# Will this change to a Trainium2 kernel pass its check?

The kernel runs 3 model parts in a row (internlm, longf, tinymoe) on the 8 cores of one Trainium2 chip. It is written with Tile and Bass and kept as a source tree under src/, which a build step joins into one file. The check builds it, runs it in the instruction-level simulator with the race detector on, and compares the outputs with a reference. The source before the change passes.

## The change

~~~diff
--- a/src/longf/handover.py
+++ b/src/longf/handover.py
@@ -20,8 +20,13 @@
         g.wait_ge(getattr(s, f"x2r{l}"), X_IN)
     l, lo = divmod(LOCAL_TOKEN[me], 128)
     g.tensor_copy(t.lown, t.lx[:, l, :, lo : lo + 64]).then_inc(s.xl, 1)
-def out_sp(k, arm):
-    k.nc.sync.wait_ge(*((k.s.pc, 2) if rank(arm) < MATES else (k.s.yb0, 2)))
+def part_out_sp(k, _):
+    k.nc.sync.wait_ge(k.s.pc, 2)
+def halo_out_sp(k, _):
+    k.nc.sync.wait_ge(k.s.ld, 1)
+    k.nc.sync.wait_ge(k.s.la, 1)
+def out_sp(k, _):
+    k.nc.sync.wait_ge(k.s.yb0, 2)
 def sent_sp(k):
     k.nc.sync.wait_ge(k.s.x2s, X_OUT)
     k.nc.sync.wait_ge(k.s.x2hs, HALO)
--- a/src/longf/mlp.py
+++ b/src/longf/mlp.py
@@ -22,7 +22,7 @@
         me = rank(arm)
         own = (t.xg[:, me % MATES].rearrange("p c h t -> p (c h t)"), t.x1T.rearrange("p c h t -> p (c h t)"), 0)
         send_all(g, arm, {peer: [own] for peer in order(me)[::2]}, s.x4r, s.x4s)
-def out_sp(k):
+def out_sp(k, _):
     k.nc.sync.wait_ge(k.s.xv, 1)
 def up_pe(k, q):
     pe, t, s, acc = k.nc.tensor, k.t, k.s, k.bank[ROWS[q]]
--- a/src/longf/parts.py
+++ b/src/longf/parts.py
@@ -17,7 +17,7 @@
         rows = slice(64 * (peer % 2), 64 * (peer % 2) + 64)
         moves[peer] = [(t.got2[64 * h : 64 * h + 64, me % MATES], t.part2[rows, tile, HALF * h : HALF * h + HALF], 64 * h) for h in range(2)]
     send_all(g, arm, moves, getattr(s, f"x4b{me % MATES}"), s.x4bs)
-def out_sp(k):
+def out_sp(k, _):
     k.nc.sync.wait_ge(k.s.dc, 2)
 def summed(k):
     return k.bank[6][:, 0:HALF]
--- a/src/longf/plan.py
+++ b/src/longf/plan.py
@@ -38,7 +38,7 @@
 def load_rows(k, name, lo=0, hi=6):
     dst, source = {"wo2": (k.t.wo2, "w_o"), "wu": (k.t.wu, "w_up"), "wd": (k.t.wd, "w_down")}[name]
     src = k.ins["longf_" + source].rearrange("(c p) n -> p c n", p=128)
-    if lo == 0:
+    if name not in k.stream.numbers:
         k.stream.book(name, 6)
     for c in range(lo, hi):
         k.stream.start(k.stream.numbers[name][c], dst[:, c], src[:, c], SHORT)
--- a/src/longf/scatter.py
+++ b/src/longf/scatter.py
@@ -8,6 +8,6 @@
         heads, lo = [(h, HEADS * (me % MATES) + h) for h in range(HEADS)], LOCAL_TOKEN[peer]
         moves[peer] = [(t.mixo[64 * (n % 2) : 64 * (n % 2) + 64, n // 2], t.lmix[:, h, lo : lo + 64], 64 * (n % 2)) for h, n in heads]
     send_all(g, arm, moves, getattr(s, f"x3r{me % MATES}"), s.x3s)
-def out_sp(k):
+def out_sp(k, _):
     k.nc.sync.wait_ge(k.s.me, FIRST_UNIT + UNITS)
 
--- a/src/order/experts.py
+++ b/src/order/experts.py
@@ -4,8 +4,7 @@
 from src.tinymoe import down, enter, experts, plan, reduce
 def sp(k):
     k.stream.window = 4
-    plan.load_parts(k, 7, 3, 6)
-    plan.load_pieces(k, 8, 15)
+    plan.load_pieces(k, 9, 15)
 def pe(k):
     enter.spread_pe(k)
     warm.pe(k, 2, 1)
--- a/src/order/longf.py
+++ b/src/order/longf.py
@@ -1,32 +1,20 @@
-from src.common import stream
-from src.common.routes import IDS, rank
+from src.common.routes import IDS
 from src.internlm import gather
 from src.internlm import output as first
-from src.internlm.config import MATES
 from src.longf import attend, handover, plan, scatter
 from src.tinymoe import gates
 from src.tinymoe import plan as mplan
 def sp(k):
     k.stream.window = 2
     small = plan.small(k) + mplan.small(k)
-    for c in range(10):
+    for c in range(12):
         plan.load_rows(k, *(("wo2", c, c + 1) if c < 6 else ("wu", c - 6, c - 5)))
-        for part in small[c : c + 1] if c < 7 else small[2 * c - 7 : 2 * c - 5]:
+        for part in small[c : c + 1] if c < 11 else small[c:]:
             k.stream.start(*part)
-    k.stream.book("piece1", 6)
-    for arm in k.nc.sync.switch_core_id(n=IDS):
-        k.stream.window = 2
-        plan.load_rows(k, "wu", 4, 6)
-        mplan.load_parts(k, 1, 0, 2 if rank(arm) < MATES else 4)
-        handover.out_sp(k, arm)
-        k.stream.window = stream.RING
-        if rank(arm) < MATES:
-            mplan.load_parts(k, 1, 2, 4)
-    mplan.load_parts(k, 1, 4, 6)
-    plan.load_rows(k, "wd")
-    mplan.load_parts(k, 2, 0, 2)
-    k.stream.window = 2
-    mplan.load_parts(k, 2, 2, 3)
+    mplan.run(k, *(
+        [(1, 0, 2), handover.part_out_sp, "full", (1, 2, 6), ("wd", 0, 6), "slow", (2, 0, 1)],
+        [(1, 0, 1), handover.halo_out_sp, "full", (1, 1, 6), handover.out_sp, ("wd", 0, 6), (2, 0, 6), (3, 0, 2), "slow", (3, 2, 4)],
+    ))
 def pe(k):
     fill = [(b, lo, lo + 4) for b in range(4) for lo in (0, 4)]
     steps = {"s": attend.scores_pe, "t": attend.turn_pe, "o": attend.mix_pe}
--- a/src/order/mlp.py
+++ b/src/order/mlp.py
@@ -1,4 +1,4 @@
-from src.common import stream, warm
+from src.common import warm
 from src.common.routes import IDS, rank
 from src.internlm import deliver
 from src.internlm import output as first
@@ -8,17 +8,13 @@
 from src.tinymoe import plan as mplan
 from src.tinymoe.config import SOURCES
 def sp(k):
-    load = mplan.load_parts
-    for pause, full, slow in (
-        (scatter.out_sp, [(2, 3, 6), (3, 0, 3)], [(3, 3, 4)]),
-        (mlp.out_sp, [(3, 4, 6), (4, 0, 6), (5, 0, 6)], [(6, 0, 3)]),
-        (parts.out_sp, [(6, 3, 6)], [(7, 0, 3)]),
-    ):
-        pause(k)
-        for k.stream.window, todo in ((stream.RING, full), (2, slow)):
-            for part in todo:
-                load(k, *part)
-    enter.sent_sp(k, (0, 1, 2))
+    mix, rows, part = scatter.out_sp, mlp.out_sp, parts.out_sp
+    mplan.run(k, *(
+        [mix, "full", (2, 1, 6), (3, 0, 4), "slow", (3, 4, 5), rows, "full", (3, 5, 6), (4, 0, 6), (5, 0, 6), (6, 0, 6), "slow", (7, 0, 2),
+         part, "full", (7, 2, 6), (8, 0, 2), "slow", (8, 2, 3), enter.sent_sp, "full", (8, 3, 6)],
+        [mix, "full", (3, 4, 6), (4, 0, 6), "slow", (5, 0, 1), rows, "full", (5, 1, 6), (6, 0, 6), (7, 0, 5), "slow", (7, 5, 6), (8, 0, 1),
+         part, "full", (8, 1, 6)],
+    ))
 def pe(k):
     output.begin_pe(k)
     first.rest_begin_pe(k, False)
@@ -54,7 +50,7 @@
             enter.spread_scale_pe(k)
         if rank(arm) < MATES:
             deliver.pe(k)
-        warm.pe(k, 14 if rank(arm) < MATES else 6, 5)
+        warm.pe(k, 6, 5)
 def act(k):
     output.act(k)
     k.nc.scalar.preload_act_table_set("gelu_apprx_tanh_and_others")
--- a/src/tinymoe/enter.py
+++ b/src/tinymoe/enter.py
@@ -41,10 +41,9 @@
     k.nc.vector.wait_ge(k.s.hw, 1)
     k.nc.vector.wait_ge(k.s.hp, 2)
     k.nc.vector.tensor_tensor(k.t.hown, k.t.picked, scales(k).unsqueeze(1).to_broadcast([64, CHUNKS, ROWS]), ALU.mult).then_inc(k.s.hw, 1)
-def sent_sp(k, cores):
-    for arm in k.nc.sync.switch_core_id(n=IDS):
-        if rank(arm) in cores:
-            k.nc.sync.wait_ge(k.s.hw, 2)
+def sent_sp(k, me):
+    if me < SOURCES:
+        k.nc.sync.wait_ge(k.s.hw, 2)
 def send(k, arm):
     g, t, s, me = k.nc.gpsimd, k.t, k.s, rank(arm)
     if me < SOURCES:
--- a/src/tinymoe/plan.py
+++ b/src/tinymoe/plan.py
@@ -1,9 +1,11 @@
 from src.common.arena import LAST, R1, R2, R4, SLOTS
-from src.common.stream import SHORT
+from src.common.routes import IDS, rank
+from src.common.stream import RING, SHORT
 from src.common.types import BF, F32
-from src.internlm.config import MIX_OUT, PART_OUT, TILES, UNITS
+from src.internlm.config import MATES, MIX_OUT, PART_OUT, TILES, UNITS
 from src.internlm.norm import there
 from src.longf.config import X_OUT
+from src.longf.plan import load_rows
 from src.tinymoe.config import CHUNKS, PIECES
 PLACES = {
     "h": (R1 + 41600, (128, 3, 12, 32), BF), "y2": (R2 + 28288, (96, 1536), BF), "part": (R2 + 3712, (128, 12, 96), BF),
@@ -48,4 +50,22 @@
 def load_pieces(k, lo, hi):
     for j in range(lo, hi):
         load_parts(k, j, 0, CHUNKS)
+def run(k, *halves):
+    for j in dict.fromkeys(j for half in halves for j, *_ in (step for step in half if isinstance(step, tuple))):
+        if isinstance(j, int) and f"piece{j}" not in k.stream.numbers:
+            k.stream.book(f"piece{j}", len(parts_of(k, j)))
+        elif not isinstance(j, int) and j not in k.stream.numbers:
+            k.stream.book(j, 6)
+    window = k.stream.window
+    for arm in k.nc.sync.switch_core_id(n=IDS):
+        k.stream.window = window
+        for step in halves[rank(arm) // MATES]:
+            if step == "full":
+                k.stream.window = RING
+            elif step == "slow":
+                k.stream.window = 2
+            elif isinstance(step, tuple):
+                (load_parts if isinstance(step[0], int) else load_rows)(k, *step)
+            else:
+                step(k, rank(arm))
 
~~~

## Review

The change reorders the stream of weight loads per half of the cores. Question: how does src/tinymoe/plan.py place and book pieces, and what does each load wait for?

~~~text
$ cat -n src/tinymoe/plan.py | sed -n '1,60p'
1	from src.common.arena import LAST, R1, R2, R4, SLOTS
2	from src.common.stream import SHORT
3	from src.common.types import BF, F32
4	from src.internlm.config import MIX_OUT, PART_OUT, TILES, UNITS
5	from src.internlm.norm import there
6	from src.longf.config import X_OUT
7	from src.tinymoe.config import CHUNKS, PIECES
8	PLACES = {
9	    "h": (R1 + 41600, (128, 3, 12, 32), BF), "y2": (R2 + 28288, (96, 1536), BF), "part": (R2 + 3712, (128, 12, 96), BF),
10	    "sg": (R2 + 19072, (128, 2, 4, 96), F32), "hid3": (R2 + 12928, (128, 2, 4, 96), BF),
11	    "got": (R4, (128, 8, 96), BF), "goth": (R4 + 1536, (64, 8, 96), BF), "gm": (R4 + 6400, (128, 12), BF), "gt": (R4 + 6432, (96, 5), BF),
12	    "gtf": (R4 + 6464, (96, 5), F32), "gb": (R4 + 6496, (128, 5, 96), F32), "xn": (R4 + 8416, (128, 384), BF), "hown": (R4 + 9184, (64, 12, 32), BF), "hx": (R2 + 32128, (64, 3, 12, 32), BF),
13	    "tb": (R4 + 9952, (96, 192), BF), "onesf": (LAST, (64, 64), F32), "pickr": (LAST + 256, (64, 32), F32), "picked": (LAST + 384, (64, 12, 32), BF), "diag": (R2 + 19072, (96, 5, 96), BF),
14	    **{f"piece{j}": (SLOTS[j % len(SLOTS)], (128, 4, 1536) if kind == "down" else (128, 12, 512), BF) for j, (kind, _) in enumerate(PIECES)},
15	}
16	LOCAL = "gp gq rq xs hp hw hr hs mg mu sl sb hd dw yy pd pa sm su".split()
17	REMOTE = [*(f"x5r{r}" for r in range(3)), "x6r0", "x6r1", "x7r"]
18	SENT = ["x5s", "x6s", "x7s"]
19	EARLY = 9
20	def room(k, j):
21	    s = k.s
22	    if j >= len(SLOTS):
23	        return [(s.mg, 1), (s.mu, 1), (s.mg, 2)][j - len(SLOTS) : j - len(SLOTS) + 1]
24	    zone_a = [(s.tx, 2 * TILES), (s.sq, there(TILES - 1)), (s.acc, TILES)]
25	    units = [(s.pv, UNITS)]
26	    sends = [(s.nt, 2), (s.x1s, MIX_OUT), (s.x1ps, PART_OUT), (s.x2s, X_OUT)]
27	    return [[(s.tx, 6), (s.sq, 9)], [], zone_a, zone_a, units, units, [(s.lo, 1)], [(s.oo, 3)], [(s.oo, 3)], [(s.up, 3)], [(s.dn, 2), (s.yp, 2)], sends][j]
28	def small(k):
29	    parts = [(k.t.gt, k.ins["tinymoe_gates"][:]), (k.t.gm, k.ins["tinymoe_g_m"].rearrange("(p c) -> p c", c=CHUNKS))]
30	    return [(*k.stream.book(name, 1), *part) for name, part in zip(("gates", "gm"), parts)]
31	def parts_of(k, j):
32	    kind, e = PIECES[j]
33	    dst, src = getattr(k.t, f"piece{j}"), k.ins["tinymoe_w_" + kind][e]
34	    if kind == "down":
35	        src, step = src.rearrange("(f p) n -> p f n", p=128), 1
36	    else:
37	        src, step = src.rearrange("(p c) n -> p c n", c=CHUNKS), 2 if j < EARLY else 4
38	    return [(dst[:, c : c + step], src[:, c : c + step]) for c in range(0, dst.shape[1], step)]
39	def load_parts(k, j, lo, hi):
40	    name, parts = f"piece{j}", parts_of(k, j)
41	    if lo == 0:
42	        for sem, value in room(k, j):
43	            k.nc.sync.wait_ge(sem, value)
44	        if name not in k.stream.numbers:
45	            k.stream.book(name, len(parts))
46	    for n, part in list(zip(k.stream.numbers[name], parts))[lo:hi]:
47	        k.stream.start(n, *part, SHORT if j < EARLY else None)
48	def load_pieces(k, lo, hi):
49	    for j in range(lo, hi):
50	        load_parts(k, j, 0, CHUNKS)
~~~

The file places piece j at SLOTS[j % len(SLOTS)] (line 14) and waits for room(k, j) only when lo == 0 (lines 41-43); booking happens after the room wait. Next question: how does the stream number, window and start transfers?

~~~text
$ cat -n src/common/stream.py | sed -n '1,70p'
1	from math import prod
2	RING, SHORT, BIG = 16, 1024, 2**15
3	class Stream:
4	    def __init__(self, nc, tc):
5	        self.nc, self.ring = nc, [tc.alloc_semaphore(f"ring{n}") for n in range(RING)]
6	        self.numbers, self.next, self.window, self.big = {}, 0, RING, set()
7	    def book(self, name, count):
8	        assert name not in self.numbers, name
9	        self.numbers[name] = range(self.next, self.next + count)
10	        self.next += count
11	        return self.numbers[name]
12	    def start(self, n, dst, src, cut=None):
13	        if n >= RING:
14	            self.there(self.nc.sync, n - RING)
15	        if prod(dst.shape) >= BIG:
16	            earlier = sorted(m for m in self.big if m < n)
17	            if self.window < RING and len(earlier) >= self.window:
18	                self.there(self.nc.sync, earlier[-self.window])
19	            self.big.add(n)
20	        self.nc.sync.dma_start(dst, src, max_dma_last_dim=cut).then_inc(self.ring[n % RING], 16)
21	    def load(self, name, *parts, cut=None):
22	        for n, (dst, src) in zip(self.book(name, len(parts)), parts):
23	            self.start(n, dst, src, cut)
24	    def wait(self, engine, *names):
25	        for name in names:
26	            for part in range(len(self.numbers[name])):
27	                self.wait_part(engine, name, part)
28	    def wait_part(self, engine, name, part):
29	        self.there(engine, self.numbers[name][part])
30	    def there(self, engine, n):
31	        engine.wait_ge(self.ring[n % RING], 16 * (n // RING + 1))
~~~

The placement lines of src/tinymoe/plan.py name SLOTS, R1, R2 and R4 from src/common/arena.py without showing their values. Next question: what offsets do the slots have, and which regions do they overlap?

~~~text
$ cat -n src/common/arena.py | sed -n '1,70p'
1	from src.common.types import BF, F32
2	CONST = 16512
3	R1 = CONST + 3136
4	R2 = R1 + 43904
5	R4 = R2 + 41504
6	A = R4 + 10336
7	PIECE = 12288
8	B = A + 3 * PIECE
9	C = B + 38912
10	LAST = C + 3 * PIECE
11	assert LAST + 1152 <= 229344
12	SLOTS = [A, B, A + PIECE, A + 2 * PIECE, R1 + 1664, R1 + 13952, C, B + PIECE, B + 2 * PIECE, C + PIECE, C + 2 * PIECE, R1 + 26240]
13	BANKS = {
14	    0: "x transposed (chunks 0..7); scores of units 6, 7 and 8; scores of longf units 12, 15; longf output, down and the sum of its parts; expert sum",
15	    1: "x transposed (chunks 8..15); q/k transposed of tile 4; scores of unit 8; weights of unit 9; internlm output, the last tile for longf, tile 0 and the rest; longf down; expert sum",
16	    2: "q/k/v, even tiles; scores of unit 9; longf k of the second tile; weights of odd longf units; longf up; y0 turned back; expert sum",
17	    3: "q/k/v, odd tiles; internlm output for longf; scores of unit 9; longf q/v of the second tile; mix of odd longf units; longf up; y0 of tile 0 turned back; gate, even",
18	    4: "q/k transposed of tiles 0..3, weights of a unit transposed; x1 transposed; norms; up, even",
19	    5: "scores, even units; internlm output for longf; longf k of the first tile; longf up; gate, odd; added slices",
20	    6: "scores, odd units; internlm output for longf; longf q/v of the first tile; longf down; up, odd",
21	    7: "mix of a unit; gates of the expert layer; longf down; rows of the expert layer (5 and 6 too); expert sum",
22	}
23	class Places:
24	    def __init__(self, tensors):
25	        self.tensors, self.used = tensors, set()
26	    def __getattr__(self, name):
27	        self.used.add(name)
28	        return self.tensors[name]
29	def place(nc, places):
30	    return Places({n: nc.alloc_sbuf_tensor_at(n, list(shape), dtype, offset=at)[:] for n, (at, shape, dtype) in places.items()})
31	def banks(nc):
32	    every = nc.alloc_psum_tensor("banks", [128, 8, 512], F32)
33	    return [every[:, b] for b in range(8)], [every[:, b].bitcast(BF) for b in range(8)], every[:]
~~~

Lines 13-14 of src/common/stream.py make transfer n wait for n-16, and src/common/arena.py line 12 gives the slots. Hazards: early piece 1 rows at B, wd, pieces 2 and 3 on live bytes, ring order, new waits, import cycle. Who touches ld, la, pc, yb0, hw?

~~~text
$ grep -rnE '\bs\.(ld|la|pc|yb0|hw)\b|"[a-z0-9 ]*\b(ld|la|pc|yb0)\b[a-z0-9 ]*"' src
src/tinymoe/enter.py:36:    k.nc.tensor.wait_ge(k.s.hw, 2)
src/tinymoe/enter.py:39:    k.nc.vector.tensor_copy(k.t.picked.rearrange("p c t -> p (c t)"), k.bank[7][0:64, 0 : ROWS * CHUNKS]).then_inc(k.s.hw, 1)
src/tinymoe/enter.py:41:    k.nc.vector.wait_ge(k.s.hw, 1)
src/tinymoe/enter.py:43:    k.nc.vector.tensor_tensor(k.t.hown, k.t.picked, scales(k).unsqueeze(1).to_broadcast([64, CHUNKS, ROWS]), ALU.mult).then_inc(k.s.hw, 1)
src/tinymoe/enter.py:47:            k.nc.sync.wait_ge(k.s.hw, 2)
src/tinymoe/enter.py:51:        g.wait_ge(s.hw, 2)
src/internlm/output.py:25:    k.nc.vector.tensor_copy(k.t.pf[:, j, 0:2].rearrange("p b t -> p (b t)"), k.bank[bank][:, 0:256]).then_inc(k.s.pc, 1)
src/internlm/output.py:28:    k.nc.vector.tensor_copy(k.t.yT[:, j, 0:2].rearrange("p b t -> p (b t)"), k.bank[bank][:, 0:256]).then_inc(k.s.yb0, 1)
src/internlm/output.py:33:        for sem, value in ((s.te, UNITS), (s.pc, 2), (s.yb0, 2)):
src/internlm/plan.py:19:LOCAL = "idl con sq tx xe acc rp ra ve kt ke sc mx ex rc nm nw pt te pv me pp pc ob yb0 oo ys yp nt nv".split()
src/internlm/gather.py:17:    k.nc.gpsimd.wait_ge(k.s.pc, j + 1)
src/order/attention.py:90:    attend.scores_pe(k, 9, [(s.pc, 1)])
src/order/attention.py:101:    lproject.pe(k, 0, 0, (s.yb0, 2))
src/order/attention.py:116:    output.next_pe(k, 0, 5, [(s.pc, 1)])
src/order/attention.py:124:    lproject.pe(k, 0, 1, (s.yb0, 1))
src/longf/handover.py:7:    g.wait_ge(s.yb0, j + 1)
src/longf/handover.py:13:    g.wait_ge(s.ld, n)
src/longf/handover.py:14:    g.wait_ge(s.la, n)
src/longf/handover.py:24:    k.nc.sync.wait_ge(*((k.s.pc, 2) if rank(arm) < MATES else (k.s.yb0, 2)))
src/longf/project.py:36:    dve.tensor_scalar(t.q[0:64, 1, here], acc[0:64, 128:256], SCALE, None, ALU.mult).then_inc(k.s.ld, 1)
src/longf/project.py:41:    a.copy(t.vv[:, l], acc[:, 128:320]).then_inc(k.s.la, 1)
src/longf/plan.py:17:LOCAL = "lk lq ld la xl wj lo st pr rs ct xb xf xt xv up ge dn dc dd zz yb".split()
src/longf/attend.py:12:        free = [(k.s.ld, 2), (k.s.la, 2), (k.s.con, RANKED)]
~~~

The slot offsets in line 12 of src/common/arena.py mean nothing without the neighbours, and the semaphore list named src/internlm/plan.py. Question: what lies in B and C before, and how are the ring numbers begun?

~~~text
$ cat -n src/internlm/plan.py | sed -n '1,70p'
1	from src.common.arena import A, B, C, PIECE, R1, R4
2	from src.common.routes import IDS, rank
3	from src.common.types import BF, F32
4	from src.internlm.config import CHUNKS, FIRST, HEAD_CHUNKS, MATES, OWN, TILES, columns_of, tile_of
5	W = B + PIECE
6	PLACES = {
7	    "gain": (R1, (128, 16), BF), "cs": (R1 + 32, (128, 2, 5, 64), BF), "ssq": (R1 + 1312, (128, 8), F32), "rms": (R1 + 1344, (128, 8), F32),
8	    "lnv": (R1 + 1376, (128, 8), F32), "stat": (R1 + 1408, (128, 16, 4), F32), "rot": (R1 + 1664, (128, 2, 4, 3, 64), F32),
9	    "qk": (R1 + 7808, (128, 2, 3, 128), BF), "qkT": (R1 + 9344, (128, 3, 640), BF), "v": (R1 + 13184, (128, 5, 128), BF), "hT": (R1 + 14464, (128, 2, 16, 128), BF),
10	    "p": (R1 + 22656, (128, 2, 640), BF), "pn": (R1 + 25216, (128, 2, 640), BF), "pT": (R1 + 27776, (128, 2, 640), BF),
11	    "mine": (R1 + 30336, (128, 5, 256), BF), "xo": (R1 + 32896, (128, 2, 512), BF), "xo0": (R1 + 34944, (64, 512), BF),
12	    "yT": (R1 + 36992, (128, 2, 4, 128), BF), "yT0": (R1 + 39040, (128, 4, 64), BF), "yn": (R1 + 39552, (128, 2, 512), BF), "yn0": (R1 + 38528, (64, 512), BF),
13	    "junk": (R4, (128, 2048), BF),
14	    "x": (A, (128, 5, 2048), BF), "wq": (A + 20480, (128, 16, 256), BF), "wk": (A + 28672, (128, 16, 128), BF), "wv": (A + 32768, (128, 16, 128), BF),
15	    "wo": (W, (128, 8, 512), BF), "mixT": (W + 8192, (128, 5, 4, 2, 128), BF),
16	    "pf": (B + 3 * PIECE, (128, 2, 4, 128), BF), "pr": (R4 + 4096, (128, 2, 4, 128), BF), "pf0": (R1 + 35968, (128, 4, 64), BF), "pr0": (R1 + 36480, (128, 4, 64), BF),
17	    "own": (C + 34560, (128, 2, 2, 128), F32), "own0": (R1 + 26240, (128, 4, 64), F32),
18	}
19	LOCAL = "idl con sq tx xe acc rp ra ve kt ke sc mx ex rc nm nw pt te pv me pp pc ob yb0 oo ys yp nt nv".split()
20	REMOTE = [*(f"x1t{n}" for n in range(5)), *(f"x1p{n}" for n in range(4)), "y0r"]
21	SENT = ["x1s", "x1ps", "y0s"]
22	def rows_of_x(k, i):
23	    return k.t.x[:, i], k.ins["internlm_x"][128 * i : 128 * i + 128, :]
24	def load(k):
25	    t, ins, load = k.t, k.ins, k.stream.load
26	    by_chunk = lambda n: ins["internlm_" + n].rearrange("(p c) n -> p c n", c=CHUNKS)
27	    half = lambda dst, n, h: (dst[:, 8 * h : 8 * h + 8], by_chunk(n)[:, 8 * h : 8 * h + 8])
28	    load("x0", rows_of_x(k, 0))
29	    load("gain", (t.gain, ins["internlm_g_a"].rearrange("(p c) -> p c", c=CHUNKS)))
30	    numbers = {w: k.stream.book(w, 2) for w in ("wk", "wv")}
31	    for h in range(2):
32	        for w in ("wk", "wv"):
33	            k.stream.start(numbers[w][h], *half(getattr(t, w), "w_" + w[1], h))
34	        if h == 0:
35	            load("x1", rows_of_x(k, 1))
36	    load("wq", half(t.wq, "w_q", 0), half(t.wq, "w_q", 1))
37	    load("x2", rows_of_x(k, 2))
38	    by_tile = lambda n: ins["internlm_" + n].rearrange("(i p) e -> p i e", p=128)
39	    load("turn", (t.cs[:, 0], by_tile("cos")), (t.cs[:, 1], by_tile("sin")))
40	def load_more(k):
41	    for i in range(3, TILES):
42	        k.stream.load(f"x{i}", rows_of_x(k, i))
43	def load_output(k):
44	    t, x = k.t, k.ins["internlm_x"]
45	    numbers = k.stream.book("xo", 4), k.stream.book("wo", 4)
46	    for arm in k.nc.sync.switch_core_id(n=IDS):
47	        die = rank(arm) // MATES
48	        rows = x[128 * tile_of(die, 0) : 128 * tile_of(die, OWN)].rearrange("(j p) n -> p j n", j=OWN)
49	        w = k.ins["internlm_w_o"].rearrange("(d c p) n -> d p c n", c=HEAD_CHUNKS, p=128)[die]
50	        own, own0, weights = [], [], []
51	        for lo, to, n in columns_of(rank(arm)):
52	            own.append((t.xo[:, :, to : to + n], rows[:, :, lo : lo + n]))
53	            own0.append((t.xo0[:, to : to + n], x[FIRST * die : FIRST * die + FIRST, lo : lo + n]))
54	            weights += [(t.wo[:, c : c + 4, to : to + n], w[:, c : c + 4, lo : lo + n]) for c in range(0, HEAD_CHUNKS, 4)]
55	        for j, part in zip((*numbers[0], *numbers[1]), (*own, *own0, *weights)):
56	            k.stream.start(j, *part)
~~~

The change alters load_rows in src/longf/plan.py and adds an import of this plan into src/tinymoe/plan.py. Question: where are wo2, wu and wd, what does this plan import, and what books the small transfers and the row loads?

~~~text
$ cat -n src/longf/plan.py | sed -n '1,60p'
1	from src.common.arena import C, R2
2	from src.common.stream import SHORT
3	from src.common.types import BF, F32
4	from src.longf.config import B_3, B_K, B_Q, B_V, HALF, QUARTER
5	PLACES = {
6	    "q": (R2, (128, 2, 256), BF), "kk": (R2 + 1024, (128, 2, 384), BF), "vv": (R2 + 2560, (128, 3, 192), BF),
7	    "lx": (R2 + 3712, (128, 2, 6, 128), BF), "p2": (R2 + 6784, (128, 2, 384), BF), "lown": (R2 + 8320, (128, 6, 64), BF), "lmix": (R2 + 9088, (64, 3, 256), BF),
8	    "mixo": (R2 + 10624, (128, 6, 64), BF), "tmp": (R2 + 11392, (128, 384), F32), "x1": (R2 + 12928, (128, 384), F32),
9	    "x1b": (R2 + 14464, (128, 384), BF), "x1T": (R2 + 15232, (128, 3, 2, 64), BF), "xg": (R2 + 16000, (128, 4, 3, 2, 64), BF), "hid": (R2 + 19072, (128, 6, 256), BF),
10	    "part2": (R2 + 22144, (128, 2, 768), BF), "w3": (R2 + 22144, (128, 6, 128), BF), "pn2": (R2 + 25216, (128, 2, 384), BF), "pT2": (R2 + 26752, (128, 2, 384), BF), "got2": (R2 + 28288, (128, 4, 384), BF), "x1l": (R2 + 31360, (128, 384), BF),
11	    "y1b": (R2 + 34432, (128, 384), BF), "rows": (R2 + 35200, (128, 1536), BF), "vec": (R2 + 38272, (128, 4, 384), BF),
12	    "bn": (R2 + 41408, (128, 6), F32), "mv": (R2 + 41440, (128, 2), F32),
13	    "ln": (R2 + 41472, (128, 8), F32),
14	    "wq2": (C, (128, 6, 192), BF), "wk2": (C + 2304, (128, 6, 192), BF), "wv2": (C + 4608, (128, 6, 192), BF), "wo2": (C + 6912, (128, 6, 768), BF),
15	    "wu": (C + 16128, (128, 6, 768), BF), "wd": (C + 25344, (128, 6, 768), BF),
16	}
17	LOCAL = "lk lq ld la xl wj lo st pr rs ct xb xf xt xv up ge dn dc dd zz yb".split()
18	REMOTE = ["x2r0", "x2r1", "x2h", *(f"x{n}{r}" for n in ("3r", "4b") for r in range(4)), "x4r", "y1r"]
19	SENT = ["x2s", "x2hs", "x3s", "x4s", "x4bs", "y1s"]
20	def heads(k):
21	    loads = []
22	    for dst, n in ((k.t.wk2, "w_k"), (k.t.wq2, "w_q"), (k.t.wv2, "w_v")):
23	        rows = k.ins["longf_" + n].rearrange("(m r) n -> r m n", r=QUARTER)
24	        parts = [(dst[:, 0:4], rows[0:128]), *((dst[64 * a : 64 * a + 64, 4:6], rows[128:QUARTER, a::2]) for a in range(2))]
25	        loads += [(j, *part) for j, part in zip(k.stream.book("heads_" + n, len(parts)), parts)]
26	    return loads
27	def load_biases(k):
28	    row = lambda n, lo, hi: k.ins["longf_" + n][lo:hi].unsqueeze(0)
29	    parts = ((B_V, "b_v", 0, 192), (B_Q, "b_q", 0, 192), (B_K, "b_k", 0, 128), (B_3 + 64, "b_k", 128, 192))
30	    k.stream.load("biases", *((k.t.rows[64:65, at : at + hi - lo], row(n, lo, hi)) for at, n, lo, hi in parts))
31	def small(k):
32	    row = lambda n, lo, hi: k.ins["longf_" + n][lo:hi].unsqueeze(0)
33	    half = lambda n, h: row(n, HALF * h, HALF * h + HALF).to_broadcast([64, HALF])
34	    names = {"bo": [(k.t.rows[0:1, 768:1536], row("b_o", 0, 768))]}
35	    names["vec"] = [(k.t.vec[64 * h : 64 * h + 64, j], half(n, h)) for j, n in enumerate(("g_a", "b_a", "g_m", "b_m")) for h in range(2)]
36	    names |= {n: [(k.t.rows[part : part + 1, 0:768], row(bias, 0, 768))] for n, bias, part in (("bup", "b_up", 0), ("bdown", "b_down", 32))}
37	    return [(j, *part) for name, parts in names.items() for j, part in zip(k.stream.book(name, len(parts)), parts)]
38	def load_rows(k, name, lo=0, hi=6):
39	    dst, source = {"wo2": (k.t.wo2, "w_o"), "wu": (k.t.wu, "w_up"), "wd": (k.t.wd, "w_down")}[name]
40	    src = k.ins["longf_" + source].rearrange("(c p) n -> p c n", p=128)
41	    if lo == 0:
42	        k.stream.book(name, 6)
43	    for c in range(lo, hi):
44	        k.stream.start(k.stream.numbers[name][c], dst[:, c], src[:, c], SHORT)
~~~

Those lines put small at 13 transfers (1 + 8 + 1 + 1 in longf, 2 in tinymoe), so 11 plus small[11:] start all; wd and wu share bytes only with later pieces. On half 1, parts 0 to 3 of piece 3 now start before the me wait of scatter.out_sp. Who raises tx, sq, acc, pv, lo, oo, xv, me, dc?

~~~text
$ grep -rnE '\.(tx|sq|acc|pv|lo|oo|xv|me|dc)\b[,)]|there\(|clear' src
src/tinymoe/gates.py:16:    pe.wait_ge(s.me, FIRST_UNIT + UNITS)
src/tinymoe/down.py:10:        pe.wait_ge(s.dc, 2)
src/tinymoe/plan.py:24:    zone_a = [(s.tx, 2 * TILES), (s.sq, there(TILES - 1)), (s.acc, TILES)]
src/tinymoe/plan.py:25:    units = [(s.pv, UNITS)]
src/tinymoe/plan.py:27:    return [[(s.tx, 6), (s.sq, 9)], [], zone_a, zone_a, units, units, [(s.lo, 1)], [(s.oo, 3)], [(s.oo, 3)], [(s.up, 3)], [(s.dn, 2), (s.yp, 2)], sends][j]
src/main.py:19:    k.t.used.clear()
src/internlm/turn.py:14:        last.then_inc(k.s.tx, 1)
src/internlm/turn.py:20:        dve.wait_ge(k.s.acc, i - 1)
src/internlm/turn.py:21:    dve.wait_ge(k.s.tx, 2 * i + b + 1)
src/internlm/norm.py:7:def there(i):
src/internlm/norm.py:22:    a.activation(t.junk[:, HALF * h : HALF * h + HALF], t.x[:, LAST, HALF * h : HALF * h + HALF], ACT.Square, accum_out=t.ssq[:, LAST + h : LAST + h + 1]).then_inc(k.s.sq, 1)
src/internlm/output.py:39:            last.then_inc(s.oo, 1)
src/internlm/output.py:55:        last.then_inc(k.s.oo, 1)
src/internlm/output.py:58:    dve.wait_ge(k.s.oo, 1)
src/internlm/output.py:63:    dve.wait_ge(k.s.oo, 3 if own else 2)
src/internlm/project.py:20:        last.then_inc(k.s.acc, 1)
src/internlm/project.py:27:    dve.wait_ge(k.s.sq, there(i))
src/internlm/project.py:28:    dve.wait_ge(k.s.acc, i + 1)
src/internlm/project.py:43:    a.wait_ge(k.s.sq, there(i))
src/internlm/attend.py:40:    free = [(k.s.ve, i + 1), *([(k.s.me, u)] if u else [])]
src/internlm/deliver.py:10:    pe.wait_ge(s.me, FIRST_UNIT + UNITS)
src/internlm/gather.py:6:    g.wait_ge(s.me, GROUP * (ORDER.index(i) + 1))
src/common/stream.py:14:            self.there(self.nc.sync, n - RING)
src/common/stream.py:18:                self.there(self.nc.sync, earlier[-self.window])
src/common/stream.py:29:        self.there(engine, self.numbers[name][part])
src/common/stream.py:30:    def there(self, engine, n):
src/common/softmax.py:49:        engine.wait_ge(k.s.pv, u - 1)
src/common/softmax.py:59:    accumulate(pe, mix, ((v, weights[:, 128 * j : 128 * j + 128]) for j, v in enumerate(values))).then_inc(k.s.pv, 1)
src/common/softmax.py:61:    engine.wait_ge(k.s.pv, u + 1)
src/common/softmax.py:63:    copy(dst, mix).then_inc(k.s.me, 1)
src/longf/parts.py:14:    g.wait_ge(s.dc, n + 1)
src/longf/parts.py:21:    k.nc.sync.wait_ge(k.s.dc, 2)
src/longf/parts.py:25:    k.nc.tensor.wait_ge(k.s.dc, 1)
src/longf/output.py:26:    last.then_inc(s.lo, 1)
src/longf/output.py:32:    dve.wait_ge(s.lo, 1)
src/longf/mlp.py:17:    k.nc.vector.tensor_copy(k.t.x1T.rearrange("p c h t -> p (c h t)"), k.bank16[4][:, 0:HALF]).then_inc(k.s.xv, 1)
src/longf/mlp.py:21:        g.wait_ge(s.xv, 1)
src/longf/mlp.py:26:    k.nc.sync.wait_ge(k.s.xv, 1)
src/longf/mlp.py:31:        pe.wait_ge(s.me, FIRST_UNIT + UNITS)
src/longf/mlp.py:59:            pe.wait_ge(s.me, FIRST_UNIT + UNITS)
(43 lines in all)
~~~

The rooms of pieces 2 and 3 are to cover the earlier users of the bytes these pieces take. Question for the tensor engine's projection: which reads stand before the last rise of acc in src/internlm/project.py?

~~~text
$ cat -n src/internlm/project.py | sed -n '1,60p'
1	from src.common.types import ACT, ALU
2	from src.internlm.config import CHUNKS
3	from src.internlm.norm import there
4	COLUMNS = {"wk": (256, 384), "wv": (384, 512), "wq": (0, 256)}
5	ALL = ("wk", "wv", "wq")
6	def pe(k, i, lo, hi, parts=ALL):
7	    pe, t, acc = k.nc.tensor, k.t, k.bank[2 + i % 2]
8	    if lo == 0 and i >= 2:
9	        pe.wait_ge(k.s.rp, i - 1)
10	        pe.wait_ge(k.s.ve, i - 1)
11	    for c in range(lo, hi):
12	        if c % 8 == 0:
13	            pe.wait_ge(k.s.xe, 2 * i + c // 8 + 1)
14	            for w in parts if i == 0 else ():
15	                k.stream.wait_part(pe, w, c // 8)
16	        for w in parts:
17	            a, b = COLUMNS[w]
18	            last = pe.matmul(acc[:, a:b], t.hT[:, i % 2, c], getattr(t, w)[:, c], start=c == 0 and w == "wk", stop=c == CHUNKS - 1, skip_group_check=True)
19	    if hi == CHUNKS and "wq" in parts:
20	        last.then_inc(k.s.acc, 1)
21	def products_dve(k, i):
22	    dve, t = k.nc.vector, k.t
23	    if i == 0:
24	        k.stream.wait(dve, "turn")
25	    if i >= 2:
26	        dve.wait_ge(k.s.ra, 2 * (i - 1))
27	    dve.wait_ge(k.s.sq, there(i))
28	    dve.wait_ge(k.s.acc, i + 1)
29	    heads = k.bank[2 + i % 2][:, 0:384].rearrange("t (h e) -> t h e", h=3)
30	    lo, hi = heads[:, :, 0:64], heads[:, :, 64:128]
31	    cos, sin = (t.cs[:, n, i].unsqueeze(1).to_broadcast([128, 3, 64]) for n in range(2))
32	    for n, (part, turn) in enumerate(((lo, cos), (hi, sin), (hi, cos), (lo, sin))):
33	        last = dve.scalar_tensor_tensor(t.rot[:, i % 2, n], part, t.rms[:, i : i + 1], turn, ALU.mult, ALU.mult)
34	    last.then_inc(k.s.rp, 1)
35	def sums(k, i, half, engine):
36	    if i >= 2:
37	        engine.wait_ge(k.s.kt, i - 1)
38	    engine.wait_ge(k.s.rp, i + 1)
39	    rot, qk = k.t.rot[:, i % 2], k.t.qk[:, i % 2]
40	    engine.tensor_tensor(qk[:, :, 64 * half : 64 * half + 64], rot[:, 2 * half], rot[:, 2 * half + 1], ALU.add if half else ALU.subtract).then_inc(k.s.ra, 1)
41	def value_act(k, i):
42	    a, t = k.nc.scalar, k.t
43	    a.wait_ge(k.s.sq, there(i))
44	    a.wait_ge(k.s.rp, i + 1)
45	    a.activation(t.v[:, i], k.bank[2 + i % 2][:, 384:512], ACT.Copy, scale=t.rms[:, i : i + 1]).then_inc(k.s.ve, 1)
~~~

acc reaches 5 with the last projection on the tensor engine. The lines of src/order/attention.py that name pc and yb0 lie at 90 to 124. Question: in the rest, on which engines do ld and la rise?

~~~text
$ cat -n src/order/attention.py | sed -n '160,239p'
160	    project.value_act(k, 4)
161	    attend.turned_act(k, 6)
162	    attend.turned_act(k, 7)
163	    heads.act(k, 4)
164	    attend.exp_act(k, 8)
165	    attend.exp_act(k, 9)
166	    attend.turned_act(k, 8)
167	    attend.turned_act(k, 9)
168	    by_half(k, k.nc.scalar, first_act, second_act)
169	def first_act(k):
170	    lproject.act(k, 0, 0)
171	    lproject.act(k, 1, 1)
172	def second_act(k):
173	    lproject.act(k, 0, 1)
174	    lproject.act(k, 1, 0)
175	def dve(k):
176	    for i in range(2):
177	        for b in range(2):
178	            turn.dve(k, i, b)
179	    project.products_dve(k, 0)
180	    turn.dve(k, 2, 0)
181	    turn.dve(k, 2, 1)
182	    project.products_dve(k, 1)
183	    turn.dve(k, 3, 0)
184	    turn.dve(k, 3, 1)
185	    attend.max_dve(k, 0)
186	    attend.max_dve(k, 1)
187	    softmax.reciprocal_dve(k, 0)
188	    project.products_dve(k, 2)
189	    attend.weigh(k, 1)
190	    attend.mixed_dve(k, 0)
191	    attend.mixed_dve(k, 1)
192	    attend.max_dve(k, 2)
193	    attend.max_dve(k, 3)
194	    attend.weigh(k, 2)
195	    softmax.reciprocal_dve(k, 3)
196	    project.products_dve(k, 3)
197	    project.sums(k, 3, 1, k.nc.vector)
198	    turn.dve(k, 4, 0)
199	    attend.mixed_dve(k, 2)
200	    attend.mixed_dve(k, 3)
201	    attend.max_dve(k, 4)
202	    attend.max_dve(k, 5)
203	    attend.weigh(k, 4)
204	    attend.weigh(k, 5)
205	    turn.dve(k, 4, 1)
206	    attend.mixed_dve(k, 4)
207	    attend.mixed_dve(k, 5)
208	    attend.max_dve(k, 6)
209	    attend.max_dve(k, 7)
210	    attend.weigh(k, 6)
211	    attend.weigh(k, 7)
212	    project.products_dve(k, 4)
213	    project.sums(k, 4, 1, k.nc.vector)
214	    by_half(k, k.nc.vector, first_dve, second_dve)
215	def first_dve(k):
216	    attend.mixed_dve(k, 6)
217	    attend.mixed_dve(k, 7)
218	    output.part_dve(k, 0, 3)
219	    attend.max_dve(k, 8)
220	    attend.max_dve(k, 9)
221	    output.next_dve(k, 0, 5)
222	    output.next_dve(k, 1, 6)
223	    attend.weigh(k, 8)
224	    attend.weigh(k, 9)
225	    attend.mixed_dve(k, 8)
226	    attend.mixed_dve(k, 9)
227	    lproject.dve(k, 0, 0)
228	    lproject.dve(k, 1, 1)
229	    for u in (10, 11):
230	        lattend.max_dve(k, u)
231	    output.part_dve(k, 1, 1)
232	def second_dve(k):
233	    output.part_dve(k, 0, 5)
234	    output.part_dve(k, 1, 6)
235	    attend.mixed_dve(k, 6)
236	    attend.mixed_dve(k, 7)
237	    attend.max_dve(k, 8)
238	    attend.max_dve(k, 9)
239	    attend.weigh(k, 8)
~~~

ld rises on the vector and la on the scalar engine. Line 22 of src/internlm/norm.py reads x on the scalar engine. Question: does sq at there(4) cover the last read of x?

~~~text
$ cat -n src/internlm/norm.py | sed -n '1,45p'
1	from src.common import root
2	from src.common.consts import EPS
3	from src.common.types import ACT
4	from src.internlm.config import TILES, WIDTH
5	HALF = WIDTH // 2
6	LAST = TILES - 1
7	def there(i):
8	    return 3 * i + 3 if i < LAST else 3 * LAST + 5
9	def act(k, i):
10	    a, t, sq = k.nc.scalar, k.t, k.s.sq
11	    if i == 0:
12	        a.wait_ge(k.s.con, EPS)
13	    k.stream.wait(a, f"x{i}")
14	    a.activation(t.junk, t.x[:, i], ACT.Square, accum_out=t.ssq[:, i : i + 1]).then_inc(sq, 1)
15	    a.wait_ge(sq, 3 * i + 1)
16	    here = slice(i, i + 1)
17	    root.act(k, sq, 3 * i + 1, t.ssq[:, here], t.lnv[:, here], t.rms[:, here], 1.0 / WIDTH, t.eps6)
18	def half_act(k, h):
19	    a, t = k.nc.scalar, k.t
20	    if h == 0:
21	        k.stream.wait(a, f"x{LAST}")
22	    a.activation(t.junk[:, HALF * h : HALF * h + HALF], t.x[:, LAST, HALF * h : HALF * h + HALF], ACT.Square, accum_out=t.ssq[:, LAST + h : LAST + h + 1]).then_inc(k.s.sq, 1)
23	def last_act(k):
24	    a, t, sq = k.nc.scalar, k.t, k.s.sq
25	    a.wait_ge(sq, 3 * LAST + 2)
26	    a.activation(t.ssq[:, LAST + 2 : LAST + 3], t.ssq[:, LAST + 1 : LAST + 2], ACT.Identity, scale=1.0 / WIDTH, bias=t.eps6).then_inc(sq, 1)
27	    a.wait_ge(sq, 3 * LAST + 3)
28	    here = slice(LAST, LAST + 1)
29	    root.act(k, sq, 3 * LAST + 3, t.ssq[:, here], t.lnv[:, here], t.rms[:, here], 1.0 / WIDTH, t.ssq[:, LAST + 2 : LAST + 3])
~~~

The changed order lets src/order/mlp.py start pieces 4 to 8 in two ways, and the semaphore list showed src/tinymoe/enter.py raising hw. Question: are the picks and the scaling that raise hw in this section?

~~~text
$ cat -n src/order/mlp.py | sed -n '76,125p'
76	def dve(k):
77	    first.rest_dve(k, False)
78	    gates.dve(k)
79	    output.dve(k)
80	    mlp.turned_dve(k)
81	    first.rest_dve(k, True)
82	    output.rest_dve(k)
83	    for tile in range(2):
84	        parts.copy(k, tile, k.nc.vector)
85	    for arm in k.nc.vector.switch_core_id(n=IDS):
86	        finish.dve(k)
87	        if rank(arm) < SOURCES:
88	            enter.picked_dve(k)
89	            enter.scale_dve(k)
90	            enter.scaled_dve(k)
91	def pool(k):
92	    mlp.share_pool(k)
93	    for arm in k.nc.gpsimd.switch_core_id(n=IDS):
94	        first_half = rank(arm) < MATES
95	        if not first_half:
96	            first.add_pool(k)
97	            deliver.send_all(k, arm)
98	        for tile in range(2):
99	            parts.send(k, arm, tile)
100	        if first_half:
101	            first.add_pool(k)
102	            enter.send(k, arm)
103	            deliver.send_all(k, arm)
104	PROGRAMS = (sp, pool, pe, act, dve)
~~~

Readers of ring transfers decide whether a stage waits for a piece that the sync engine starts only later. Question: which lines in src call stream.wait or wait_part, and for which names?

~~~text
$ grep -rnE 'stream\.wait|wait_part\(|stream\.there' src
src/tinymoe/gates.py:6:    k.stream.wait(dve, "gates")
src/tinymoe/down.py:21:            k.stream.wait_part(pe, f"piece{j}", f)
src/tinymoe/experts.py:16:        k.stream.wait_part(pe, f"piece{j}", n)
src/tinymoe/enter.py:64:    k.stream.wait(dve, "gm")
src/internlm/turn.py:7:    k.stream.wait(pe, f"x{i}")
src/internlm/turn.py:18:        k.stream.wait(dve, "gain")
src/internlm/norm.py:13:    k.stream.wait(a, f"x{i}")
src/internlm/norm.py:21:        k.stream.wait(a, f"x{LAST}")
src/internlm/project.py:15:                k.stream.wait_part(pe, w, c // 8)
src/internlm/project.py:24:        k.stream.wait(dve, "turn")
src/common/stream.py:27:                self.wait_part(engine, name, part)
src/common/stream.py:28:    def wait_part(self, engine, name, part):
src/order/attention.py:80:    k.stream.wait(k.nc.tensor, "xo", "wo")
src/order/attention.py:108:    k.stream.wait(k.nc.tensor, "xo", "wo")
src/longf/output.py:9:    k.stream.wait(pe, "bo", "wo2")
src/longf/output.py:31:    k.stream.wait(dve, "vec")
src/longf/mlp.py:30:        k.stream.wait(pe, "bup", "wu")
src/longf/mlp.py:62:            k.stream.wait(pe, "bdown", "wd")
src/longf/project.py:7:    k.stream.wait(g, "heads_w_q", "heads_w_k")
src/longf/project.py:13:        k.stream.wait(pe, "heads_w_k", "heads_w_q", "heads_w_v", "biases")
~~~

src/order/mlp.py lines 85 to 90 raise hw in this section, and the listed piece readers are down.py line 21 and experts.py line 16. Still open is how Tile lowers the per-core sync branches. Does the check accept the changed kernel?

## Verdict

1. The change gives each half its own load order, moves parts of pieces 2 to 8 earlier on one half or both (parts 1 and 2 of piece 2 go later on half 0), adds waits on ld and la, and shortens a warm-up.
2. Piece 1 at B and wd at C + 25344: the printed placements (internlm/plan.py 15-17, longf/plan.py 14-15) put no earlier tensor there.
3. Pieces 2 and 3 on x, wq, wk and wv: tx 10, sq 17 and acc 5 follow the last reads (norm.py 14-29, project.py 18-20). Half 1 loses the later me wait for parts 0 to 3 of piece 3, but the room suffices.
4. Ring: within the lists given to run, both halves issue in number order. With 13 small transfers, wo2 row c needs small c-3, already started; each window wait names a started transfer.
5. Counts: ld rises on vector, la on scalar, hw on vector, each in order.
6. Blocking weighs most: the sync waits for values of the same or an earlier section, and pieces are read in experts code (down.py 21, experts.py 16), so likely no cycle.
7. The import adds no visible cycle. Tile's lowering of the longer branches was not read; it stays open, at low weight.

Forecast: passes.

## The check

~~~text
tile_stack_internlm_longf_tinymoe.py: 44 modules, 1879 lines
Relative error of output 0 in the simulator: 3.482e-03
Relative error of output 1 in the simulator: 5.736e-03
Relative error of output 2 in the simulator: 6.972e-03
1 passed
~~~

## What the pass rests on

The changed kernel passed, with three errors below 1e-2. The room oo 3 of piece 7 now stands before dc 2, behind xv, where reads of wo and mixT may still be outstanding. Question: does the simulator's race detector judge by order or by overlap in time?

~~~text
$ grep -rnE 'RaceCondition|race_detect|RaceDetect|happens.before|vector.clock' lib/concourse
(library or docs, not printed)
~~~

Nothing has yet shown how the detector decides. Question: does a page under docs describe when the race detector reports two accesses to the same bytes?

~~~text
$ grep -rnE '[Rr]ace.?([Dd]etect|[Cc]ondition)|data race' docs
(library or docs, not printed)
~~~

Question: does the room line of src/tinymoe/plan.py stand unchanged now, and is the run function below it as in the change?

~~~text
$ cat -n src/tinymoe/plan.py | sed -n '20,75p'
20	SENT = ["x5s", "x6s", "x7s"]
21	EARLY = 9
22	def room(k, j):
23	    s = k.s
24	    if j >= len(SLOTS):
25	        return [(s.mg, 1), (s.mu, 1), (s.mg, 2)][j - len(SLOTS) : j - len(SLOTS) + 1]
26	    zone_a = [(s.tx, 2 * TILES), (s.sq, there(TILES - 1)), (s.acc, TILES)]
27	    units = [(s.pv, UNITS)]
28	    sends = [(s.nt, 2), (s.x1s, MIX_OUT), (s.x1ps, PART_OUT), (s.x2s, X_OUT)]
29	    return [[(s.tx, 6), (s.sq, 9)], [], zone_a, zone_a, units, units, [(s.lo, 1)], [(s.oo, 3)], [(s.oo, 3)], [(s.up, 3)], [(s.dn, 2), (s.yp, 2)], sends][j]
30	def small(k):
31	    parts = [(k.t.gt, k.ins["tinymoe_gates"][:]), (k.t.gm, k.ins["tinymoe_g_m"].rearrange("(p c) -> p c", c=CHUNKS))]
32	    return [(*k.stream.book(name, 1), *part) for name, part in zip(("gates", "gm"), parts)]
33	def parts_of(k, j):
34	    kind, e = PIECES[j]
35	    dst, src = getattr(k.t, f"piece{j}"), k.ins["tinymoe_w_" + kind][e]
36	    if kind == "down":
37	        src, step = src.rearrange("(f p) n -> p f n", p=128), 1
38	    else:
39	        src, step = src.rearrange("(p c) n -> p c n", c=CHUNKS), 2 if j < EARLY else 4
40	    return [(dst[:, c : c + step], src[:, c : c + step]) for c in range(0, dst.shape[1], step)]
41	def load_parts(k, j, lo, hi):
42	    name, parts = f"piece{j}", parts_of(k, j)
43	    if lo == 0:
44	        for sem, value in room(k, j):
45	            k.nc.sync.wait_ge(sem, value)
46	        if name not in k.stream.numbers:
47	            k.stream.book(name, len(parts))
48	    for n, part in list(zip(k.stream.numbers[name], parts))[lo:hi]:
49	        k.stream.start(n, *part, SHORT if j < EARLY else None)
50	def load_pieces(k, lo, hi):
51	    for j in range(lo, hi):
52	        load_parts(k, j, 0, CHUNKS)
53	def run(k, *halves):
54	    for j in dict.fromkeys(j for half in halves for j, *_ in (step for step in half if isinstance(step, tuple))):
55	        if isinstance(j, int) and f"piece{j}" not in k.stream.numbers:
56	            k.stream.book(f"piece{j}", len(parts_of(k, j)))
57	        elif not isinstance(j, int) and j not in k.stream.numbers:
58	            k.stream.book(j, 6)
59	    window = k.stream.window
60	    for arm in k.nc.sync.switch_core_id(n=IDS):
61	        k.stream.window = window
62	        for step in halves[rank(arm) // MATES]:
63	            if step == "full":
64	                k.stream.window = RING
65	            elif step == "slow":
66	                k.stream.window = 2
67	            elif isinstance(step, tuple):
68	                (load_parts if isinstance(step[0], int) else load_rows)(k, *step)
69	            else:
70	                step(k, rank(arm))
~~~

race_detector.pyi line 75 names sender clocks, so the detector likely judges by order; the room line, now line 29, stands unchanged. Question: does dropping the oo 3 wait of piece 7 alone make the check report an unordered pair on the bytes of wo and mixT?

Piece 7 lies at B + PIECE, over wo and the start of mixT. Before the change its load stood behind dc 2, which follows the last rest_pe on the tensor engine. The change starts it after xv and before dc 2, while src/order/mlp.py still has rest_pe (True, 2, 4, 8) and (True, 3, 0, 8) after mlp.turn_pe. The room wait oo 3 is what is seen to order these reads before the write. Without it the load should be an unordered write against the matmul reads of wo or mixT, likely a RaceCondition.

~~~diff
--- a/src/tinymoe/plan.py
+++ b/src/tinymoe/plan.py
@@ -26,7 +26,7 @@
     zone_a = [(s.tx, 2 * TILES), (s.sq, there(TILES - 1)), (s.acc, TILES)]
     units = [(s.pv, UNITS)]
     sends = [(s.nt, 2), (s.x1s, MIX_OUT), (s.x1ps, PART_OUT), (s.x2s, X_OUT)]
-    return [[(s.tx, 6), (s.sq, 9)], [], zone_a, zone_a, units, units, [(s.lo, 1)], [(s.oo, 3)], [(s.oo, 3)], [(s.up, 3)], [(s.dn, 2), (s.yp, 2)], sends][j]
+    return [[(s.tx, 6), (s.sq, 9)], [], zone_a, zone_a, units, units, [(s.lo, 1)], [], [(s.oo, 3)], [(s.up, 3)], [(s.dn, 2), (s.yp, 2)], sends][j]
 def small(k):
     parts = [(k.t.gt, k.ins["tinymoe_gates"][:]), (k.t.gm, k.ins["tinymoe_g_m"].rearrange("(p c) -> p c", c=CHUNKS))]
     return [(*k.stream.book(name, 1), *part) for name, part in zip(("gates", "gm"), parts)]
~~~

Data race: the race detector should raise RaceCondition between a sync-engine load of piece 7 and a tensor-engine matmul of rest_pe that reads wo or mixT.

~~~text
tile_stack_internlm_longf_tinymoe.py: 44 modules, 1879 lines
E   concourse.bass_interp.WorkerRaceCondition: Worker process crashed during simulation: 1 (exit code 1), 2 (exit code 1), 3 (exit code 1)
E   Worker 1 raised bass_rust.RaceCondition: Single-core race (core 0)
E   WRITE(timed_kernel/piece7_199) without proper synchronization with prior op READ(timed_kernel/wo_133) which is PE instruction #713, but this WRITE is only synchronized with PE instructions through #708. The current op is SDMA packets on HWDGE queue of SP (qSPDynamicHW) engines 0,1,2,3,4,5,6,7,8,9,10,11,12,13,14,15 (#106 on engine 0).
E   Prior Instruction I-68340 :  PE Matmult out=[dt.float32@banks_set+768:[[4096, 128], [1, 256]]] in=[dt.bfloat16@timed_kernel/mixT_134_set:[[5120, 128], [1024, 2], [1, 128]], dt.bfloat16@timed_kernel/wo_133_set+384:[[4096, 128], [1, 128]]] start_tensor_calc=False stop_tensor_calc=False tile_size=(128, 128) tile_position=(0, 0)  layer=timed_kernel
E   Current Instruction I-54939 :  SP DMACopy wait:S[ring8]>=112 out=[dt.bfloat16@timed_kernel/piece7_199_set:[[6144, 128], [512, 3], [1, 512]]] in=[dt.bfloat16@tinymoe_w_down_set+786432:[[1536, 128], [512, 3], [1, 512]]] queue=qSPDynamicHW mode=Copy oob_is_err=True cce_op=AluOpType.bypass single_packet=False ant_dge_precooked=True  update:S[ring10]+=16 layer=timed_kernel
E   Prior READ AP: PhysicalAccessPattern(ap=[[4096, 128], [1, 128]], offset=384, dtype=dt.bfloat16, dynamic_ap_info=None, memref='timed_kernel/wo_133', memsetref='timed_kernel/wo_133_set', shape_register=None, bass_ap=None)
E   Current WRITE AP: PhysicalAccessPattern(ap=[[6144, 128], [512, 3], [1, 512]], offset=0, dtype=dt.bfloat16, dynamic_ap_info=None, memref='timed_kernel/piece7_199', memsetref='timed_kernel/piece7_199_set', shape_register=None, bass_ap=None)
E   Shadow view of prior READ:2256
E   Shadow view of current WRITE:3006
E   Prior Instruction Traceback:
E     File "test_sim_stack_internlm_longf_tinymoe.py", line 1161, in test_tile_stack_internlm_longf_tinymoe
E       _rtest()
E     File "test_sim_stack_internlm_longf_tinymoe.py", line 867, in test_tile_stack_internlm_longf_tinymoe
E       _ret = tile_stack_internlm_longf_tinymoe_kernel(tc, ins, outs)
E     File "src/main.py:45, in tile_stack_internlm_longf_tinymoe_kernel
E       section(k, name, programs, begun and getattr(k.s, begun), {n: getattr(k.s, sem) for n, sem in outputs.items()})
E     File "src/main.py:25, in section
E       program(k)
E     File "src/order/mlp.py:30, in order_mlp__pe
E       internlm_output__rest_pe(k, True, 3, 0, 8)
E     File "src/internlm/output.py:53, in internlm_output__rest_pe
E       last = common_matmul__accumulate(k.nc.tensor, internlm_output__rest_block(k, b), pairs, new=new, done=end == internlm_config__HEAD_CHUNKS)
E     File "src/common/matmul.py:4, in common_matmul__accumulate
E       last = pe.matmul(out, left, right, start=new and n == 0, stop=done and n == len(pairs) - 1, skip_group_check=True)
E   Current Instruction Traceback:
E     File "test_sim_stack_internlm_longf_tinymoe.py", line 1161, in test_tile_stack_internlm_longf_tinymoe
E       _rtest()
E     File "test_sim_stack_internlm_longf_tinymoe.py", line 867, in test_tile_stack_internlm_longf_tinymoe
E       _ret = tile_stack_internlm_longf_tinymoe_kernel(tc, ins, outs)
E     File "src/main.py:45, in tile_stack_internlm_longf_tinymoe_kernel
E       section(k, name, programs, begun and getattr(k.s, begun), {n: getattr(k.s, sem) for n, sem in outputs.items()})
E     File "src/main.py:25, in section
E       program(k)
E     File "src/order/mlp.py:12, in order_mlp__sp
E       tinymoe_plan__run(k, *(
E     File "src/tinymoe/plan.py:68, in tinymoe_plan__run
E       (tinymoe_plan__load_parts if isinstance(step[0], int) else longf_plan__load_rows)(k, *step)
E     File "src/tinymoe/plan.py:49, in tinymoe_plan__load_parts
E       k.stream.start(n, *part, common_stream__SHORT if j < tinymoe_plan__EARLY else None)
E     File "src/common/stream.py:20, in start
E       self.nc.sync.dma_start(dst, src, max_dma_last_dim=cut).then_inc(self.ring[n % common_stream__RING], 16)
E   caused by RuntimeError: in instruction I-54939: OpDebugInfo(OpDebugInfoData { op_name: None, tensorizer_id: None, filename: Some("tile_stack_internlm_longf_tinymoe.py"), lineno: Some(688), bass_funcname: Some("common_stream__Stream.start"), kernel_name: Some("test_tile_stack_internlm_longf_tinymoe:timed_kernel"), 
E   (The other workers' errors are in this exception's `raised`, and on stderr.)
1 failed
~~~

## Why

Piece 7 sits at B + PIECE, on top of wo. The change starts its load after the xv wait and before the dc 2 wait. There the room entry oo 3 in src/tinymoe/plan.py orders it behind the tensor engine: src/internlm/output.py raises oo at line 55, after the rest_pe matmuls of line 53. With that entry the check passed; with only that entry removed, worker 1 raised RaceCondition: the write to piece7 was synchronized with PE instructions through #708, while #713, in rest_pe (True, 3, 0, 8), reads wo. The runs do not isolate the rooms of the other pieces, the ring order or the new ld and la waits. In these kernels the load of piece 7 held where its waits covered the last matmul reading wo, and failed where they stopped short of it.

Read before the verdict: src/tinymoe/plan.py:1-60, src/common/stream.py:1-70, src/common/arena.py:1-70, src/internlm/plan.py:1-70, src/longf/plan.py:1-60, src/internlm/project.py:1-60, src/order/attention.py:160-239, src/internlm/norm.py:1-45, src/order/mlp.py:76-125.
